# Will this change to a Trainium2 kernel pass its check?

The kernel runs 3 model parts in a row (starcoder3, gmlpb, pe) on the 8 cores of one Trainium2 chip. It is written with Tile and Bass and kept as a source tree under src/, which a build step joins into one file. The check builds it, runs it in the instruction-level simulator with the race detector on, and compares the outputs with a reference. The source before the change passes.

## The change

~~~diff
--- a/src/common/arena.py
+++ b/src/common/arena.py
@@ -9,7 +9,6 @@
     "beside": (5, 6, 7),
     "first_norm": (0, 1, 2, 3, 4),
     "queries": (2, 3, 4, 5, 6, 7),
-    "rotation": (0, 1),
     "turn_a": (1, 2, 3),
     "hidden": (0, 1, 2, 3, 4, 5),
     "sums_b": (6, 7),
--- a/src/common/weave.py
+++ b/src/common/weave.py
@@ -23,8 +23,10 @@
                 mixed[u] = att.out_credit[before.bank] = k.ACT.mark(k.act.copy(out, psum))
         yield i
     return mixed
-def run(k, name, att, banks, iterations, it, mix):
+def run(k, name, att, banks, iterations, it, mix, before=None):
     with section(k, name):
+        if before:
+            before()
         for _ in range(iterations):
             next(it)
         att.over()
--- a/src/pe/layer.py
+++ b/src/pe/layer.py
@@ -47,8 +47,7 @@
         send_parts(k, meet, [(t, j) for t in range(TILES) for j in range(COLS)])
         high[0].write()
         owned.base(k, 0, lambda cols: m["gm_y"][0:48, :])
-        k.rest.sums(1)
-        warm(k, 4, "pe_parts")
+        warm(k, 6, "pe_parts")
         with section(k, "pe_mid"):
             sums, turns, spare = Ring([0, 1]), Ring([2, 3]), Ring([4])
             ready = owned.collect_attention(k, sums)
@@ -59,8 +58,8 @@
             spare.over(k)
         table(k, ACT.Gelu_apprx_tanh)
         meet.gather_turned(m["pe_h2"][:], m["pe_h2_own"])
+        k.rest.sums(5)
         owned.base(k, 1, lambda cols: m["pe_x4"][:, cols])
-        k.rest.sums(4)
     outs = recv + [one.all[:] for one in high[1:]] + [half[:] for half in halves]
     with meeting(k, outs, refills=False) as meet:
         for one in high[1:]:
--- a/src/starcoder3/attend.py
+++ b/src/starcoder3/attend.py
@@ -29,7 +29,6 @@
         self.k, self.extra = k, []
         weights, turned = Ring([f"sc_p{i}" for i in range(3)]), Ring([f"sc_pT{i}" for i in range(3)])
         self.att = Attention(k, Ring(BANKS["scores"]), weights, turned, Ring(BANKS["turned"]), k.mem["small"])
-        queries.rotation.banks = self.att.banks
         self.banks = Ring(BANKS["beside"])
         self.parts = Parts(k, self.banks)
         self.queries = queries.jobs(self.banks)
@@ -45,12 +44,14 @@
         if t == 1:
             which = (range(3), range(3, 6), ())[late % HEADS]
         work = [lambda mixed, j=j: project(self.k, self.parts, t, j, mixed[t]) for j in which]
+        if late % HEADS == 0:
+            work = [lambda mixed: None] * len(work) + work
         return queries + work + [self.extra.pop(0) for _ in range(min(2, len(self.extra)))]
     def mixed_out(self, t):
         psum = self.k.bank(OUT)[:, 0 : P * HEADS].rearrange("q (h t) -> q h t", h=HEADS)
         return self.k.mem["sc_mix"][:, :, P * t : P * t + P], psum
-    def run(self, name, iterations):
-        run_woven(self.k, name, self.att, self.banks, iterations, self.it, "sc_mix")
+    def run(self, name, iterations, before=None):
+        run_woven(self.k, name, self.att, self.banks, iterations, self.it, "sc_mix", before)
 def send(k, meet, tiles):
     for t in tiles:
         meet.scatter_rows(k.mem[f"sc_recv{t}"][:], k.mem[f"sc_part{t}"][:])
--- a/src/starcoder3/layer.py
+++ b/src/starcoder3/layer.py
@@ -16,7 +16,7 @@
 def first_loads(k):
     k.stream.send(loads.rows(k))
     k.side_stream.send([loads.affine(k)])
-    k.stream.send([load for g in range(4) for load in loads.w_kv(k, g)])
+    k.stream.send([load for g in range(4) for load in loads.w_kv(k, g)], max_dma_last_dim=1536)
     k.stream.send([loads.w_q(k, g) for g in range(4)], max_dma_last_dim=2304)
 def other_vectors(k):
     name, dmas = k.vec.loads(1, gm_loads.vectors(k) + pe_loads.vectors(k))
@@ -40,16 +40,15 @@
         ln1.tables(k)
     k.stream.hold(["sc_h1B1"])
     k.stream.send(loads.residual(k))
-    k.stream.send([loads.w_o(k, h) for h in range(3)] + [loads.w_up(k, g) for g in range(2)])
+    k.stream.send([loads.w_o(k, h) for h in range(3)] + [loads.w_up(k, g) for g in range(3)])
     other_vectors(k)
     for c in (A, B):
         residual.add_bias(k, c, "b_o")
-    k.queries = q.Queries(k)
-    k.queries.run()
 def attention(k):
-    m, woven = k.mem, attend.Woven(k, k.queries)
+    queries = q.Queries(k)
+    m, woven = k.mem, attend.Woven(k, queries)
     outs = [m[f"sc_recv{t}"][:] for t in range(TILES)] + [m[f"sc_h2{c.name}{half}"][:] for c in (A, B) for half in range(2)]
-    woven.run("sc_att0", 5)
+    woven.run("sc_att0", 5, lambda: queries.run(woven.att))
     with meeting(k, outs) as meet:
         woven.run("sc_att0b", 3)
         attend.send(k, meet, [0])
@@ -59,7 +58,7 @@
         def sum_piece(mixed, j):
             residual.collect_piece(k, A, j, woven.banks)
         k.stream.hold(["sc_recv1"])
-        k.stream.send([loads.w_up(k, g) for g in range(2, 4)] + [loads.w_down(k, b) for b in range(3)])
+        k.stream.send([loads.w_up(k, 3)] + [loads.w_down(k, b) for b in range(3)])
         woven.run("sc_att1", 1)
         woven.extra = [lambda mixed, j=j: sum_piece(mixed, j) for j in range(COLS)]
         woven.parts.evacuate_by(("act",))
@@ -70,11 +69,12 @@
         woven.run("sc_att4", 1)
         parts = Parts(k, Ring(BANKS["rest"]), ("act",))
         def last_pieces(half):
-            attend.project(k, parts, TILES - 1, half)
+            for j in (range(2), range(2, 3))[half]:
+                attend.project(k, parts, TILES - 1, j)
             parts.banks.over(k)
         residual.turn_and_send(k, A, meet, BANKS["turn_a"], last_pieces)
         with section(k, "sc_att5"):
-            for j in range(2, COLS):
+            for j in range(3, COLS):
                 attend.project(k, parts, TILES - 1, j)
             parts.banks.over(k)
         attend.send(k, meet, range(3, TILES))
--- a/src/starcoder3/q.py
+++ b/src/starcoder3/q.py
@@ -1,5 +1,5 @@
 from src.common.arena import BANKS
-from src.common.order import Ring, section
+from src.common.order import Ring
 from src.common.rope import Rotation
 from src.common.rows import by_tile, natural
 from src.starcoder3.config import A, B, CHUNKS, HALF, HEADS, KT, P, PIECE, SCALE
@@ -15,7 +15,7 @@
 class Queries:
     def __init__(self, k):
         self.k, self.raws, self.begun = k, Ring([f"sc_raw{i}" for i in range(3)]), []
-        self.rotation = Rotation(k, "half_turn", self.raws, [f"sc_turn{i}" for i in range(4)], Ring(BANKS["rotation"]))
+        self.rotation = Rotation(k, "half_turn", self.raws, [f"sc_turn{i}" for i in range(4)], None)
         self.ready = {}
     def start(self, head, c, product):
         k, psum = self.k, self.k.bank(bank_of(head, c))[:, 0 : c.size]
@@ -31,18 +31,22 @@
         m = self.k.mem
         raw, out, cos, sin = natural(m["sc_k_raw"][:], c.first, c.n), m["sc_kT"], m["sc_cos"], m["sc_sin"]
         self.ready["k", c] = self.rotation.finish(out[:, c.cols], raw, None, cos[:, c.cols], sin[:, c.cols], by_tile)
-    def run(self):
+    def run(self, att):
         k = self.k
-        with section(k, "sc_q"):
-            for head in range(HEADS):
-                products(k, head, A, range(HALF))
-            for head in range(HEADS):
-                k.over(self.start(head, A, products(k, head, A, range(HALF, KT))), bank_of(head, A))
-                if head:
-                    self.finish()
-            self.keys(A)
-            self.finish()
-            self.rotation.banks.over(k)
+        self.rotation.banks = att.scores
+        for head in range(HEADS):
+            products(k, head, A, range(HALF))
+        for head in range(HEADS):
+            point = self.start(head, A, products(k, head, A, range(HALF, KT)))
+            if head < 2:
+                att.banks.free(point, at=head)
+            else:
+                att.out_credit[BANKS["mixed"]] = point
+            if head:
+                self.finish()
+            else:
+                self.keys(A)
+        self.rotation.banks = att.banks
     def jobs(self, banks):
         def some(head, n):
             point = products(self.k, head, B, range(PIECE * n, PIECE * (n + 1)))
@@ -50,8 +54,8 @@
                 banks.free(self.start(head, B, point), at=head)
         order = [(0, 0), (0, 1), (1, 0)], [(1, 1), (2, 0), (2, 1)], [(0, 2), (0, 3)], [(1, 2), (1, 3)], [(2, 2), (2, 3)]
         jobs = [[lambda mixed, one=one: some(*one) for one in ones] for ones in order] + [[]]
-        for i in (3, 4, 5):
-            jobs[i].append(lambda mixed: self.finish())
-        jobs[4].append(lambda mixed: self.keys(B))
+        for i in (0, 3, 4, 5):
+            jobs[i].insert(0, lambda mixed: self.finish())
+        jobs[1].append(lambda mixed: self.keys(B))
         return jobs
 
~~~

## Review

The diff removes the "rotation" banks from arena.py and lets q.py's Rotation borrow att.scores and later att.banks. This look, from the name rotation in the diff, asks where else src uses rotation, BANKS or out_credit, so that each reader and writer of those PSUM banks can be followed.

~~~text
$ grep -rnE 'rotation|Rotation|BANKS|out_credit|OUT\b' src
src/starcoder3/layer.py:1:from src.common.arena import BANKS
src/starcoder3/layer.py:33:        k.side_stream.send([loads.bias_kv(k), loads.vectors(k), loads.rotation(k)])
src/starcoder3/layer.py:71:        parts = Parts(k, Ring(BANKS["rest"]), ("act",))
src/starcoder3/layer.py:75:        residual.turn_and_send(k, A, meet, BANKS["turn_a"], last_pieces)
src/starcoder3/layer.py:86:        residual.turn_and_send(k, B, meet, BANKS["turn_b"], lambda half: up.half_block(k, A, 1, 3 + half))
src/starcoder3/layer.py:96:        sums = Ring(BANKS["sums_b"])
src/starcoder3/layer.py:103:        parts = Parts(k, Ring(BANKS["low"]))
src/starcoder3/q.py:1:from src.common.arena import BANKS
src/starcoder3/q.py:3:from src.common.rope import Rotation
src/starcoder3/q.py:7:    return BANKS["queries"][head + HEADS * CHUNKS.index(chunk)]
src/starcoder3/q.py:18:        self.rotation = Rotation(k, "half_turn", self.raws, [f"sc_turn{i}" for i in range(4)], Ring(BANKS["rotation"]))
src/starcoder3/q.py:22:        _, point = self.rotation.start(psum, product, k.vec("sc_b_q", head), SCALE)
src/starcoder3/q.py:29:        self.ready[head, c] = self.rotation.finish(out, raw, point, cos, sin, at=at)
src/starcoder3/q.py:33:        self.ready["k", c] = self.rotation.finish(out[:, c.cols], raw, None, cos[:, c.cols], sin[:, c.cols], by_tile)
src/starcoder3/q.py:45:            self.rotation.banks.over(k)
src/starcoder3/rest.py:1:from src.common.arena import BANKS
src/starcoder3/rest.py:17:            parts = Parts(k, Ring(BANKS["rest"]), ("act",))
src/starcoder3/rest.py:32:            banks = Ring(BANKS["rest"])
src/starcoder3/up.py:1:from src.common.arena import BANKS
src/starcoder3/up.py:7:    m, bank = k.mem, BANKS["hidden"][b]
src/starcoder3/loads.py:19:def rotation(k):
src/starcoder3/attend.py:1:from src.common.arena import BANKS
src/starcoder3/attend.py:8:OUT = BANKS["mixed"]
src/starcoder3/attend.py:11:    n, bank = t - first + 1, OUT
src/starcoder3/attend.py:31:        self.att = Attention(k, Ring(BANKS["scores"]), weights, turned, Ring(BANKS["turned"]), k.mem["small"])
src/starcoder3/attend.py:32:        queries.rotation.banks = self.att.banks
src/starcoder3/attend.py:33:        self.banks = Ring(BANKS["beside"])
src/starcoder3/attend.py:50:        psum = self.k.bank(OUT)[:, 0 : P * HEADS].rearrange("q (h t) -> q h t", h=HEADS)
src/starcoder3/ln1.py:1:from src.common.arena import BANKS
src/starcoder3/ln1.py:24:        k.over(last, *BANKS["first_norm"])
src/starcoder3/ln1.py:34:        out.append(flip(k, BANKS["first_norm"][g], blocks, m["ident"][:], 16 * TILES))
src/pe/attend.py:1:from src.common.arena import BANKS
src/pe/attend.py:9:OUT = BANKS["mixed"]
src/pe/attend.py:11:    m, dims, bank = k.mem, slice(DIM * head, DIM * head + DIM), OUT
src/pe/attend.py:25:    att, banks = Attention(k, Ring(BANKS["scores"]), weights, turned, Ring(BANKS["turned"]), m["small"]), Ring(BANKS["beside"])
src/pe/attend.py:38:        return m["pe_mix"][:, P * t : P * t + P], k.bank(OUT)[:, 0:P]
src/pe/qkv.py:4:from src.common.rope import Rotation
src/pe/qkv.py:18:        rotation = Rotation(k, "pair_turn", raws, [f"pe_turn{i}" for i in range(4)], banks)
src/pe/qkv.py:22:            raw, point = rotation.start(psum, ready, k.vec(f"pe_b_{name}"), scale)
src/pe/qkv.py:32:            rotation.finish(m[f"pe_{name}"][:], raw, point, cos, sin, at=at)
(46 lines in all)
~~~

The result shows that q.py lines 7, 18, 22, 29, 33 and 45 and starcoder3/attend.py line 32 hold the query banks and rotation ring, and no out_credit is printed under src/starcoder3. This look, from q.py in the diff, asks how start, finish, keys and jobs order raws, turn tiles and banks.

~~~text
$ cat -n src/starcoder3/q.py | sed -n '1,60p'
1	from src.common.arena import BANKS
2	from src.common.order import Ring, section
3	from src.common.rope import Rotation
4	from src.common.rows import by_tile, natural
5	from src.starcoder3.config import A, B, CHUNKS, HALF, HEADS, KT, P, PIECE, SCALE
6	def bank_of(head, chunk):
7	    return BANKS["queries"][head + HEADS * CHUNKS.index(chunk)]
8	def products(k, head, c, tiles):
9	    m, out = k.mem, by_tile(k.bank(bank_of(head, c))[:, 0 : c.size])
10	    for kt in tiles:
11	        w = m[f"sc_wq{kt // PIECE}"][:, kt % PIECE, P * head : P * head + P]
12	        moving = natural(m[f"sc_h1{c.name}{kt // HALF}"][:, :, kt % HALF, :], 0, c.n)
13	        product = k.pe.matmul(out, w, moving, start=kt == 0, stop=kt == KT - 1)
14	    return k.PE.mark(product)
15	class Queries:
16	    def __init__(self, k):
17	        self.k, self.raws, self.begun = k, Ring([f"sc_raw{i}" for i in range(3)]), []
18	        self.rotation = Rotation(k, "half_turn", self.raws, [f"sc_turn{i}" for i in range(4)], Ring(BANKS["rotation"]))
19	        self.ready = {}
20	    def start(self, head, c, product):
21	        k, psum = self.k, self.k.bank(bank_of(head, c))[:, 0 : c.size]
22	        _, point = self.rotation.start(psum, product, k.vec("sc_b_q", head), SCALE)
23	        self.begun.append((head, c, self.raws.at, point))
24	        return point
25	    def finish(self):
26	        m, (head, c, at, point) = self.k.mem, self.begun.pop(0)
27	        out, cos, sin = m["sc_q"][:, head, c.cols], m["sc_cos"][:, c.cols], m["sc_sin"][:, c.cols]
28	        raw = m[self.raws.buffers[at]][:, 0 : c.size]
29	        self.ready[head, c] = self.rotation.finish(out, raw, point, cos, sin, at=at)
30	    def keys(self, c):
31	        m = self.k.mem
32	        raw, out, cos, sin = natural(m["sc_k_raw"][:], c.first, c.n), m["sc_kT"], m["sc_cos"], m["sc_sin"]
33	        self.ready["k", c] = self.rotation.finish(out[:, c.cols], raw, None, cos[:, c.cols], sin[:, c.cols], by_tile)
34	    def run(self):
35	        k = self.k
36	        with section(k, "sc_q"):
37	            for head in range(HEADS):
38	                products(k, head, A, range(HALF))
39	            for head in range(HEADS):
40	                k.over(self.start(head, A, products(k, head, A, range(HALF, KT))), bank_of(head, A))
41	                if head:
42	                    self.finish()
43	            self.keys(A)
44	            self.finish()
45	            self.rotation.banks.over(k)
46	    def jobs(self, banks):
47	        def some(head, n):
48	            point = products(self.k, head, B, range(PIECE * n, PIECE * (n + 1)))
49	            if n == 3:
50	                banks.free(self.start(head, B, point), at=head)
51	        order = [(0, 0), (0, 1), (1, 0)], [(1, 1), (2, 0), (2, 1)], [(0, 2), (0, 3)], [(1, 2), (1, 3)], [(2, 2), (2, 3)]
52	        jobs = [[lambda mixed, one=one: some(*one) for one in ones] for ones in order] + [[]]
53	        for i in (3, 4, 5):
54	            jobs[i].append(lambda mixed: self.finish())
55	        jobs[4].append(lambda mixed: self.keys(B))
56	        return jobs
~~~

The q.py lines show start and finish share Rotation, with raws.at naming the raw buffer; the diff moves head 2's finish out of run into jobs[0]. This look, from the imported name Rotation, asks what rope.py prints when its nonblank lines are listed.

~~~text
$ grep -rnE . src/common/rope.py
1:from src.common.kern import ACT, OP
2:class Rotation:
3:    def __init__(self, k, turn, raws, temps, banks):
4:        self.k, self.turn, self.raws, self.temps, self.banks = k, turn, raws, temps, banks
5:    def start(self, psum, ready, bias, scale):
6:        k = self.k
7:        raw = k.mem[self.raws.take(k.ACT)][:, 0 : psum.shape[-1]]
8:        k.ACT.wait(ready)
9:        return raw, k.ACT.mark(k.act.activation(raw, psum, ACT.Identity, bias=bias, scale=scale))
10:    def finish(self, out, raw, ready, cos, sin, view=lambda ap: ap, at=None):
11:        k, n = self.k, cos.shape[-1]
12:        bank = k.bank(self.banks.take(k.PE))[:, 0:n]
13:        k.PE.wait(ready)
14:        turned = k.PE.mark(k.pe.matmul(view(bank), k.mem[self.turn][:], raw, start=True, stop=True))
15:        self.temps = self.temps[2:] + self.temps[:2]
16:        t1, t2 = (k.mem[self.temps[i]][:, 0:n] for i in range(2))
17:        k.DVE.wait(ready)
18:        k.DVE.mark(k.dve.tensor_tensor(view(t1), raw, view(cos), OP.mult))
19:        k.DVE.wait(turned)
20:        free = k.DVE.mark(k.dve.tensor_tensor(t2, bank, sin, OP.mult))
21:        k.DVE.wait_own()
22:        self.banks.free(free)
23:        done = k.DVE.mark(k.dve.tensor_tensor(out, t1, t2, OP.add))
24:        if at is not None:
25:            self.raws.free([turned, free], at)
26:        return done
~~~

The q.py lines show that banks.free and the raw ring come from Ring, imported from src.common.order, as does section. This look, from that import, asks how Ring.take, free, over and credits record waits in order.py, and what entering or leaving a section does.

~~~text
$ cat -n src/common/order.py | sed -n '1,80p'
1	from contextlib import contextmanager
2	class Line:
3	    def __init__(self, k, engine, name):
4	        self.k, self.engine, self.count = k, engine, 0
5	        self.sem = k.tc.alloc_semaphore(name)
6	    def mark(self, instruction):
7	        instruction.then_inc(self.sem, 1)
8	        self.count += 1
9	        return self, self.count, self.k.section_id
10	    def wait(self, *points):
11	        for point in points:
12	            if isinstance(point, list):
13	                self.wait(*point)
14	            elif point and point[2] == self.k.section_id:
15	                self.engine.wait_ge(point[0].sem, point[1])
16	    def wait_own(self):
17	        self.engine.wait_ge(self.sem, self.count)
18	class Ring:
19	    def __init__(self, buffers):
20	        self.buffers, self.credit, self.turn, self.at = list(buffers), [None] * len(buffers), 0, 0
21	    def take(self, writer):
22	        self.at = self.turn % len(self.buffers)
23	        self.turn += 1
24	        writer.wait(self.credit[self.at])
25	        return self.buffers[self.at]
26	    def free(self, points, at=None):
27	        self.credit[self.at if at is None else at] = points
28	    def over(self, k):
29	        for name, points in zip(self.buffers, self.credit):
30	            if points:
31	                k.over(points, name)
32	@contextmanager
33	def section(k, name):
34	    k.section_id += 1
35	    for line in k.lines:
36	        line.count = 0
37	    k.touched, k.listed, k.users, done = {}, {}, {}, {}
38	    with k.tc.tile_critical(name=name, done=done):
39	        yield
40	        unnamed = set(k.users) - {tensor[:].tensor.name for tensor in k.touched.values()}
41	        assert not unnamed, f"{unnamed} not named in the section: Tile would wait for everything"
42	        for name, tensor in k.touched.items():
43	            points = k.listed.get(name) or k.ends(tensor)
44	            for point in points:
45	                done.setdefault((point[0].sem, point[1]), []).append(tensor[:])
46	        for line in k.lines:
47	            if line.count:
48	                done.setdefault((line.sem, line.count), [])
49	    k.touched = k.listed = None
~~~

Lines 10-26 of rope.py show each finish taking a bank and freeing it at its last index, and lines 14 and 24-28 of order.py show that points count within one section and that Ring.free without at frees the last index. This look, from the diff, asks how starcoder3/attend.py schedules queries, ready points and banks.

~~~text
$ cat -n src/starcoder3/attend.py | sed -n '1,62p'
1	from src.common.arena import BANKS
2	from src.common.attention import Attention, Tile
3	from src.common.order import Ring
4	from src.common.parts import Parts
5	from src.common.weave import run as run_woven
6	from src.common.weave import weave
7	from src.starcoder3.config import A, B, COLS, HEADS, P, TILES, WINDOW_TILES
8	OUT = BANKS["mixed"]
9	def query_tile(k, t, head, ready):
10	    m, first, chunk = k.mem, max(0, t - WINDOW_TILES + 1), A if t < B.first else B
11	    n, bank = t - first + 1, OUT
12	    return Tile(
13	        query=lambda: m["sc_q"][:, head, P * t : P * t + P],
14	        keys=lambda: m["sc_kT"][:, P * first : P * t + P],
15	        masks=[(n - 1, "causal")] + ([(0, "window")] if n == WINDOW_TILES else []),
16	        value=lambda j: m["sc_v"][:, first + j, :],
17	        n=n,
18	        out=lambda: k.bank(bank)[:, P * head : P * head + P],
19	        bank=bank,
20	        last=head == HEADS - 1,
21	        written=lambda: [ready[head, chunk], ready["k", chunk]],
22	    )
23	def project(k, parts, t, j, ready=None):
24	    m, cols = k.mem, slice(512 * j, 512 * j + 512)
25	    pairs = [(m["sc_mix"][:, h, P * t : P * t + P], m[f"sc_wo{h}"][:, cols]) for h in range(HEADS)]
26	    parts.group(f"sc_part{t}", m[f"sc_part{t}"][:, cols], pairs, ready)
27	class Woven:
28	    def __init__(self, k, queries):
29	        self.k, self.extra = k, []
30	        weights, turned = Ring([f"sc_p{i}" for i in range(3)]), Ring([f"sc_pT{i}" for i in range(3)])
31	        self.att = Attention(k, Ring(BANKS["scores"]), weights, turned, Ring(BANKS["turned"]), k.mem["small"])
32	        queries.rotation.banks = self.att.banks
33	        self.banks = Ring(BANKS["beside"])
34	        self.parts = Parts(k, self.banks)
35	        self.queries = queries.jobs(self.banks)
36	        steps = [query_tile(k, t, head, queries.ready) for t in range(TILES) for head in range(HEADS)]
37	        self.it = weave(k, self.att, steps, HEADS, self.mixed_out, self.pieces)
38	    def pieces(self, i):
39	        late = i - HEADS - 2
40	        queries = self.queries.pop(0) if self.queries else []
41	        if late < 0:
42	            return queries
43	        t, first = late // HEADS, 2 * (late % HEADS)
44	        which = range(first, first + 2)
45	        if t == 1:
46	            which = (range(3), range(3, 6), ())[late % HEADS]
47	        work = [lambda mixed, j=j: project(self.k, self.parts, t, j, mixed[t]) for j in which]
48	        return queries + work + [self.extra.pop(0) for _ in range(min(2, len(self.extra)))]
49	    def mixed_out(self, t):
50	        psum = self.k.bank(OUT)[:, 0 : P * HEADS].rearrange("q (h t) -> q h t", h=HEADS)
51	        return self.k.mem["sc_mix"][:, :, P * t : P * t + P], psum
52	    def run(self, name, iterations):
53	        run_woven(self.k, name, self.att, self.banks, iterations, self.it, "sc_mix")
54	def send(k, meet, tiles):
55	    for t in tiles:
56	        meet.scatter_rows(k.mem[f"sc_recv{t}"][:], k.mem[f"sc_part{t}"][:])
57	assert COLS == 6
~~~

Line 14 of order.py shows waits on points of another section are dropped, and run now puts the points that start returns into att.banks and att.out_credit, as the diff shows. This look, from the name Attention at starcoder3/attend.py line 31 and from weave.py in the diff, asks in which file Attention and the functions around it are defined.

~~~text
$ grep -rnE 'class Attention|def (over|scores|run|weave|woven|ends|bank|touch|listed|send|hold)\b|run_woven|import .*Attention' src
src/starcoder3/down.py:13:def send(k, meet, which, tiles):
src/starcoder3/kv.py:5:def run(k):
src/starcoder3/kv.py:31:def send(k, meet):
src/starcoder3/q.py:34:    def run(self):
src/starcoder3/rest.py:24:    def send(self, meet, tiles):
src/starcoder3/attend.py:2:from src.common.attention import Attention, Tile
src/starcoder3/attend.py:5:from src.common.weave import run as run_woven
src/starcoder3/attend.py:52:    def run(self, name, iterations):
src/starcoder3/attend.py:53:        run_woven(self.k, name, self.att, self.banks, iterations, self.it, "sc_mix")
src/starcoder3/attend.py:54:def send(k, meet, tiles):
src/starcoder3/ln1.py:7:def run(k):
src/starcoder3/ln1.py:54:def send(k, meet, chunk):
src/pe/layer.py:18:def run(k, before):
src/pe/attend.py:2:from src.common.attention import Attention, Tile
src/pe/attend.py:6:from src.common.weave import run as run_woven
src/pe/attend.py:22:def run(k, extra):
src/pe/attend.py:46:    run_woven(k, "pe_att", att, banks, HEADS * TILES + 3, everything(), "pe_mix")
src/pe/qkv.py:14:def run(k):
src/schedule.py:10:def run(k):
src/common/kern.py:33:    def touch(self, name, tensor):
src/common/kern.py:36:    def ends(self, tensor):
src/common/kern.py:41:    def over(self, points, *names):
src/common/kern.py:49:    def bank(self, i):
src/common/stream.py:6:    def hold(self, names):
src/common/stream.py:13:    def send(self, loads, **how):
src/common/order.py:28:    def over(self, k):
src/common/weave.py:2:def weave(k, att, steps, heads, mixed_out, pieces, act_turns=lambda i: i % 3 == 2):
src/common/weave.py:26:def run(k, name, att, banks, iterations, it, mix):
src/common/root.py:6:    def send(self, meet):
src/common/root.py:15:    def send(self, meet, i):
src/common/attention.py:7:class Attention:
src/common/attention.py:58:    def over(self):
src/common/exchange.py:29:    def over(self):
src/gmlpb/layer.py:49:def run(k):
~~~

The result places Attention at line 7 of src/common/attention.py, and line 21 of starcoder3/attend.py evaluates ready[head, chunk] in a lambda. This look, from that class, asks when written() is evaluated, and how scores, turned banks and out_credit are taken and freed across the iterations.

~~~text
$ cat -n src/common/attention.py | sed -n '1,68p'
1	from src.common.flip import flip
2	from src.common.softmax import exponent, scale_rows
3	class Tile:
4	    def __init__(self, query, keys, masks, value, n, out, bank, last, written=lambda: None):
5	        self.query, self.keys, self.masks, self.value, self.n = query, keys, masks, value, n
6	        self.out, self.bank, self.last, self.written = out, bank, last, written
7	class Attention:
8	    def __init__(self, k, scores, weights, turned, banks, small):
9	        self.k, self.scores, self.weights, self.turned, self.banks, self.small = k, scores, weights, turned, banks, small
10	        self.count, self.out_credit, self.last = 0, {}, {}
11	        self.outs = set()
12	    def begin(self, tile):
13	        k, width, keys = self.k, 128 * tile.n, tile.keys()
14	        scores = k.bank(self.scores.take(k.PE))[:, 0:width]
15	        view = scores if len(keys.shape) == 2 else scores.rearrange("q (t c p) -> q t c p", c=8, p=16)
16	        k.PE.wait(tile.written())
17	        last = k.pe.matmul(view, tile.query(), keys, start=True, stop=not tile.masks)
18	        for i, (at, mask) in enumerate(tile.masks):
19	            cols = scores[:, 128 * at : 128 * at + 128]
20	            last = k.pe.matmul(cols, k.mem["ident"][:], k.mem[mask][:], start=False, stop=i == len(tile.masks) - 1)
21	        tile.slot, at = self.count % len(self.weights.buffers), 2 * (self.count % 8)
22	        self.count += 1
23	        top, tile.total = self.small[:, at : at + 1], lambda: self.small[:, at + 1 : at + 2]
24	        free = self.weights.credit[tile.slot]
25	        tile.exp = exponent(k, self.p(tile), scores, top, tile.total(), k.PE.mark(last), free)
26	        self.scores.free(tile.exp)
27	        self.last[self.weights.buffers[tile.slot]] = tile.exp
28	    def p(self, tile):
29	        return self.k.mem[self.weights.buffers[tile.slot]][:, 0 : 128 * tile.n]
30	    def middle(self, tile):
31	        tile.scaled = scale_rows(self.k, self.p(tile), tile.total(), tile.exp)
32	        self.last[self.weights.buffers[tile.slot]] = tile.scaled
33	    def turn(self, tile, on_act):
34	        k, p = self.k, self.p(tile)
35	        bank = self.banks.take(k.PE)
36	        k.PE.wait(tile.scaled)
37	        blocks = [p[:, 128 * j : 128 * j + 128] for j in range(tile.n)]
38	        view, turned = flip(k, bank, blocks, k.mem["ident"][:], 128)
39	        self.weights.credit[tile.slot] = self.last[self.weights.buffers[tile.slot]] = turned
40	        line, copy = (k.ACT, k.act.copy) if on_act else (k.DVE, k.dve.tensor_copy)
41	        tile.turned = self.turned.take(line)
42	        tile.turned_at = self.turned.at
43	        line.wait(turned)
44	        tile.ready = line.mark(copy(self.pT(tile), view))
45	        self.banks.free(tile.ready)
46	        self.last[tile.turned] = tile.ready
47	    def pT(self, tile):
48	        return self.k.mem[tile.turned][:, 0 : 128 * tile.n].rearrange("p (n w) -> p n w", w=128)
49	    def product(self, tile):
50	        k, pT = self.k, self.pT(tile)
51	        k.PE.wait(tile.ready, self.out_credit.get(tile.bank))
52	        self.outs.add(tile.bank)
53	        for j in range(tile.n):
54	            last = k.pe.matmul(tile.out(), tile.value(j), pT[:, j, :], start=j == 0, stop=j == tile.n - 1)
55	        tile.done = k.PE.mark(last)
56	        self.turned.credit[tile.turned_at] = self.last[tile.turned] = tile.done
57	        return tile.done
58	    def over(self):
59	        self.scores.over(self.k)
60	        self.banks.over(self.k)
61	        for name, point in self.last.items():
62	            self.k.over(point, name)
~~~

Line 16 of attention.py evaluates written() at begin, so ready[2, A] needs finish before that step; line 51 waits out_credit before each product. Still open are banks 2-4 versus scores, turned and mixed, the pieces order, w_up slot 2 and rest.sums. This look, from arena.py in the diff, asks which banks these names hold.

~~~text
$ cat -n src/common/arena.py | sed -n '1,80p'
1	import math
2	from concourse import mybir
3	from src.stages import WHEN
4	SLAB = 207 * 1024
5	BANKS = {
6	    "scores": (0, 1),
7	    "turned": (2, 3),
8	    "mixed": 4,
9	    "beside": (5, 6, 7),
10	    "first_norm": (0, 1, 2, 3, 4),
11	    "queries": (2, 3, 4, 5, 6, 7),
12	    "rotation": (0, 1),
13	    "turn_a": (1, 2, 3),
14	    "hidden": (0, 1, 2, 3, 4, 5),
15	    "sums_b": (6, 7),
16	    "turn_b": (0, 1, 6, 7),
17	    "low": (4, 5, 6),
18	    "rest": (6, 7),
19	}
20	class Placed:
21	    def __init__(self, name, handle, touch):
22	        self.name, self.handle, self.touch, self.shape = name, handle, touch, handle.shape
23	    def __getitem__(self, key):
24	        self.touch(self.name, self.handle)
25	        return self.handle[key]
26	class Arena:
27	    def __init__(self, nc, touch):
28	        self.nc, self.touch = nc, touch
29	        self.base = -(-nc.sbuf_base // 32) * 32
30	        nc.alloc_sbuf_tensor("arena", [128, SLAB], mybir.dt.uint8)
31	        self.placed, self.tensors = [], {}
32	    def place(self, name, shape, dtype, offset, life):
33	        size, life = math.prod(shape[1:]) * mybir.dt.size(dtype), (WHEN[life[0]], WHEN[life[1]])
34	        assert offset % 32 == 0 and offset + size <= SLAB, (name, offset, size)
35	        for other, at, length, lives in self.placed:
36	            apart = at + length <= offset or offset + size <= at or lives[1] < life[0] or life[1] < lives[0]
37	            assert apart, f"{name} {offset, size, life} meets {other} {at, length, lives}"
38	        self.placed.append((name, offset, size, life))
39	        handle = self.nc.alloc_sbuf_tensor_at(name, list(shape), dtype, offset=self.base + offset)
40	        self.tensors[name] = Placed(name, handle, self.touch)
41	    def __getitem__(self, name):
42	        return self.tensors[name]
~~~

Lines 6-11 of arena.py place head 0-2 of chunk A in banks 2, 3, 4, apart from scores 0 and 1. Line 36 lets two tiles share bytes when their declared lives do not meet, so use outside a declared life could share bytes. Which lives and offsets carry w_up group 2, wq and h1?

~~~text
$ grep -rnE 'WHEN|STAGES|sc_wu|sc_w_up|sc_raw|sc_turn|sc_pT?\{|sc_wq|"sc_h1|sc_h1\{|sc_h2|sc_mix|sc_k_raw|sc_wo|sc_res|sc_att|sc_x' src
src/stages.py:1:STAGES = """start sc_ln1 sc_kv sc_q sc_att sc_collectA sc_upA sc_upB gm_0 gm_1
src/stages.py:3:WHEN = {name: i for i, name in enumerate(STAGES)}
src/starcoder3/down.py:19:    residual = [(shifted(k, c.rows, 16 * c.first, ROWS), m[f"sc_x1{c.name}"][:, cols]) for c in CHUNKS]
src/starcoder3/down.py:25:    x1 = m[f"sc_x1{chunk.name}"]
src/starcoder3/layer.py:27:    outs = [m[f"sc_h1{c.name}{half}"][:] for c in CHUNKS for half in range(2)] + [m["sc_k_raw"][:], m["sc_v"][:]]
src/starcoder3/layer.py:41:    k.stream.hold(["sc_h1B1"])
src/starcoder3/layer.py:51:    outs = [m[f"sc_recv{t}"][:] for t in range(TILES)] + [m[f"sc_h2{c.name}{half}"][:] for c in (A, B) for half in range(2)]
src/starcoder3/layer.py:52:    woven.run("sc_att0", 5)
src/starcoder3/layer.py:54:        woven.run("sc_att0b", 3)
src/starcoder3/layer.py:56:        woven.run("sc_att0c", 2)
src/starcoder3/layer.py:58:        woven.run("sc_att0d", 1)
src/starcoder3/layer.py:63:        woven.run("sc_att1", 1)
src/starcoder3/layer.py:66:        woven.run("sc_att2", 2)
src/starcoder3/layer.py:68:        woven.run("sc_att3", 2)
src/starcoder3/layer.py:70:        woven.run("sc_att4", 1)
src/starcoder3/layer.py:76:        with section(k, "sc_att5"):
src/starcoder3/layer.py:91:    k.stream.hold(["sc_h2B1"])
src/starcoder3/kv.py:15:                    out, own = psum[:, w, 16 * c.first : 16 * c.first + c.rows], m[f"sc_h1{c.name}_own{kt // HALF}"]
src/starcoder3/kv.py:34:    meet.scatter(m["sc_k_raw"][:], m["sc_k_dup"][:].rearrange("q s t -> q (s t)"), "R q (S t) -> S q R t")
src/starcoder3/q.py:11:        w = m[f"sc_wq{kt // PIECE}"][:, kt % PIECE, P * head : P * head + P]
src/starcoder3/q.py:12:        moving = natural(m[f"sc_h1{c.name}{kt // HALF}"][:, :, kt % HALF, :], 0, c.n)
src/starcoder3/q.py:17:        self.k, self.raws, self.begun = k, Ring([f"sc_raw{i}" for i in range(3)]), []
src/starcoder3/q.py:18:        self.rotation = Rotation(k, "half_turn", self.raws, [f"sc_turn{i}" for i in range(4)], Ring(BANKS["rotation"]))
src/starcoder3/q.py:32:        raw, out, cos, sin = natural(m["sc_k_raw"][:], c.first, c.n), m["sc_kT"], m["sc_cos"], m["sc_sin"]
src/starcoder3/plan.py:10:        at(f"sc_x1{c.name}", [c.rows, WIDTH], BF16, s + 6144 * i, ("start", "end"))
src/starcoder3/plan.py:16:        at(f"sc_h2A_own{h}", [128, HALF, A.rows], BF16, places["bias0"] + 2048 + 768 * h, ("sc_collectA", "sc_upA"))
src/starcoder3/plan.py:18:        at(f"sc_h2B_own{h}", [128, HALF, B.rows], BF16, own, ("sc_collectA", "sc_upA"))
src/starcoder3/plan.py:19:        at(f"sc_h2A{h}", [128, 8, HALF, A.rows], BF16, RA + 6400 * h, ("sc_collectA", "sc_upA"))
src/starcoder3/plan.py:20:        at(f"sc_h2B{h}", [128, 8, HALF, B.rows], BF16, RA + 12800 + 9216 * h, ("sc_collectA", "sc_upB"))
src/starcoder3/plan.py:27:        part = ("sc_collectA" if t == 4 else "sc_att", "sc_att" if t < 2 else "sc_collectA")
src/starcoder3/plan.py:29:        at(f"sc_recv{t}", [128, WIDTH], BF16, RC + SLOT * t, ("sc_att", "sc_collectA"))
src/starcoder3/plan.py:43:        at(f"sc_wq{g}", [128, 6, 384], BF16, RE + 4608 * g, ("start", "sc_q"))
src/starcoder3/plan.py:44:        at(f"sc_wup{g}", [128, 6, 768], BF16, RD + 9216 * g, ("start", "sc_upB"))
src/starcoder3/plan.py:46:        at(f"sc_wo{h}", [128, WIDTH], BF16, RF + SLOT * h, ("start", "sc_collectA"))
src/starcoder3/plan.py:48:        base, first = (RE, "sc_att") if b < 3 else (RF, "sc_upA")
src/starcoder3/plan.py:51:    at("sc_x_0", [ROWS, WIDTH // 2], BF16, RC, ("start", "sc_ln1"))
src/starcoder3/plan.py:52:    at("sc_x_1", [ROWS, WIDTH // 2], BF16, RB + 4 * SLOT, ("start", "sc_ln1"))
src/starcoder3/plan.py:57:        at(f"sc_h1A_own{h}", [128, HALF, A.rows], BF16, own + 768 * h, ("start", "sc_kv"))
src/starcoder3/plan.py:58:        at(f"sc_h1B_own{h}", [128, HALF, B.rows], BF16, own + 1536 + 1152 * h, ("start", "sc_kv"))
src/starcoder3/plan.py:59:        at(f"sc_h1A{h}", [128, 8, HALF, A.rows], BF16, RA + 6400 * h, ("start", "sc_q"))
(81 lines in all)
~~~

Line 44 of plan.py gives every sc_wup group a life from start to sc_upB, so arena's check keeps group 2 apart; line 43 places sc_wq at RE. This look, from plan.py, asks who lies at the bytes of sc_raw, sc_turn, softmax tiles, sc_mix and h1 around the merged section.

~~~text
$ cat -n src/starcoder3/plan.py | sed -n '8,87p'
8	    first_norm(at)
9	    for i, c in enumerate(CHUNKS):
10	        at(f"sc_x1{c.name}", [c.rows, WIDTH], BF16, s + 6144 * i, ("start", "end"))
11	    s += 12288
12	    at("sc_bias_kv", [4, P], BF16, s, ("start", "sc_kv"))
13	    places = {"bias0": s, "att": s + 4096, "mix": s + 16640, "h2own": s + 20480, "end": s + 24320}
14	    attention(at, places)
15	    for h in range(2):
16	        at(f"sc_h2A_own{h}", [128, HALF, A.rows], BF16, places["bias0"] + 2048 + 768 * h, ("sc_collectA", "sc_upA"))
17	        own = places["end"] + 3200 if h else places["h2own"] + 2560
18	        at(f"sc_h2B_own{h}", [128, HALF, B.rows], BF16, own, ("sc_collectA", "sc_upA"))
19	        at(f"sc_h2A{h}", [128, 8, HALF, A.rows], BF16, RA + 6400 * h, ("sc_collectA", "sc_upA"))
20	        at(f"sc_h2B{h}", [128, 8, HALF, B.rows], BF16, RA + 12800 + 9216 * h, ("sc_collectA", "sc_upB"))
21	    at("sc_temp2", [128, PIECE * B.rows], F32, places["att"] + 11392, ("sc_collectA", "sc_upA"))
22	    at("sc_hidA", [128, UP_BLOCKS, 256], BF16, places["att"], ("sc_upA", "gm_1"))
23	    at("sc_hidB", [128, UP_BLOCKS, 384], BF16, places["att"] + 3072, ("sc_upA", "pe_in"))
24	    at("sc_n2A", [A.rows, WIDTH], BF16, RB, ("sc_collectA", "sc_collectA"))
25	    at("sc_n2B", [48, WIDTH], BF16, RB + SLOT, ("sc_collectA", "sc_upA"))
26	    for t in range(TILES):
27	        part = ("sc_collectA" if t == 4 else "sc_att", "sc_att" if t < 2 else "sc_collectA")
28	        at(f"sc_part{t}", [128, WIDTH], BF16, RB + SLOT * t, part)
29	        at(f"sc_recv{t}", [128, WIDTH], BF16, RC + SLOT * t, ("sc_att", "sc_collectA"))
30	        at(f"sc_low_part{t}", [128, 512], BF16, RB + SLOT * t, ("sc_upB", "gm_0"))
31	        at(f"sc_low_recv{t}", [128, 512], BF16, RC + SLOT * t, ("sc_upA", "gm_0"))
32	        at(f"sc_high_part{t}", [128, 512 * (COLS - 1)], BF16, RB + SLOT * t + 1024, ("gm_0", "pe_in"))
33	        at(f"sc_high_recv{t}", [128, 512 * (COLS - 1)], BF16, RD + 5120 * t, ("gm_0", "end"))
34	    at("sc_affine", [128, 4, KT], F32, places["end"] + 2560, ("start", "sc_upA"))
35	    at("vec_rows1", [128, 128], BF16, places["end"] + 2944, ("start", "sc_upA"))
36	    at("sc_affine_raw", [4 * PIECES, P * PIECE], BF16, RC + 4 * SLOT + 1280, ("start", "sc_ln1"))
37	    at("sc_y0", [ROWS, 512], BF16, places["end"], ("gm_0", "end"))
38	    return places
39	def weights(at):
40	    for g in range(4):
41	        at(f"sc_wk{g}", [128, 6, 256], BF16, RB + SLOT * g, ("start", "sc_kv"))
42	        at(f"sc_wv{g}", [128, 6, 256], BF16, RB + SLOT * g + 3072, ("start", "sc_kv"))
43	        at(f"sc_wq{g}", [128, 6, 384], BF16, RE + 4608 * g, ("start", "sc_q"))
44	        at(f"sc_wup{g}", [128, 6, 768], BF16, RD + 9216 * g, ("start", "sc_upB"))
45	    for h in range(HEADS):
46	        at(f"sc_wo{h}", [128, WIDTH], BF16, RF + SLOT * h, ("start", "sc_collectA"))
47	    for b in range(UP_BLOCKS):
48	        base, first = (RE, "sc_att") if b < 3 else (RF, "sc_upA")
49	        at(f"sc_wdown{b}", [128, WIDTH], BF16, base + SLOT * (b % 3), (first, "gm_1"))
50	def first_norm(at):
51	    at("sc_x_0", [ROWS, WIDTH // 2], BF16, RC, ("start", "sc_ln1"))
52	    at("sc_x_1", [ROWS, WIDTH // 2], BF16, RB + 4 * SLOT, ("start", "sc_ln1"))
53	    at("sc_temp1", [128, PIECE * B.rows], F32, RC + 4 * SLOT + 3072, ("start", "sc_ln1"))
54	    at("sc_n", [ROWS, WIDTH], BF16, RC + SLOT, ("start", "sc_ln1"))
55	    own = RC + 2 * SLOT
56	    for h in range(2):
57	        at(f"sc_h1A_own{h}", [128, HALF, A.rows], BF16, own + 768 * h, ("start", "sc_kv"))
58	        at(f"sc_h1B_own{h}", [128, HALF, B.rows], BF16, own + 1536 + 1152 * h, ("start", "sc_kv"))
59	        at(f"sc_h1A{h}", [128, 8, HALF, A.rows], BF16, RA + 6400 * h, ("start", "sc_q"))
60	        at(f"sc_h1B{h}", [128, 8, HALF, B.rows], BF16, RA + 12800 + 9216 * h, ("start", "sc_att"))
61	    at("sc_v_own", [128, 2, ROWS], BF16, RC + 2 * SLOT + 3840, ("start", "sc_kv"))
62	    at("sc_k_dup", [128, 8, ROWS], BF16, RC + 2 * SLOT + 4352, ("start", "sc_kv"))
63	    at("sc_v_dup", [ROWS, 8, 128], BF16, RC + 3 * SLOT, ("start", "sc_kv"))
64	    at("sc_rot_raw", [128, 2, TILES, 64], BF16, RC + 3 * SLOT + 2048, ("start", "sc_ln1"))
65	    at("vec_rows0", [128, 128], BF16, RC + 3 * SLOT + 4608, ("start", "sc_q"))
66	def attention(at, places):
67	    s = places["att"]
68	    at("sc_q", [128, HEADS, TOKENS], BF16, s, ("sc_q", "sc_att"))
69	    at("sc_kT", [128, TOKENS], BF16, s + 3840, ("sc_q", "sc_att"))
70	    at("sc_v", [128, TILES, 128], BF16, s + 5120, ("sc_kv", "sc_att"))
71	    for i in range(3):
72	        at(f"sc_p{i}", [128, 512], BF16, s + 6400 + 1024 * i, ("sc_att", "sc_att"))
73	        at(f"sc_pT{i}", [128, 512], BF16, s + 9472 + 1024 * i, ("sc_att", "sc_att"))
74	    for i in range(3):
75	        at(f"sc_raw{i}", [128, 384], BF16, RB + 4 * SLOT + 768 * i, ("sc_q", "sc_att"))
76	    for i in range(4):
77	        at(f"sc_turn{i}", [128, 384], BF16, RB + 4 * SLOT + 2304 + 768 * i, ("sc_q", "sc_att"))
78	    at("sc_k_raw", [128, 8, ROWS], BF16, places["bias0"] + 1024, ("start", "sc_att"))
79	    at("sc_mix", [128, HEADS, TOKENS], BF16, places["mix"], ("sc_att", "sc_collectA"))
80	    at("sc_cos", [128, TOKENS], BF16, places["h2own"], ("start", "sc_att"))
81	    at("sc_sin", [128, TOKENS], BF16, places["h2own"] + 1280, ("start", "sc_att"))
~~~

Lines 59-60 and 72-81 of plan.py keep sc_p, sc_pT, sc_raw, sc_turn and h1 in separate byte ranges. This look, from weave.py in the diff, asks in which order begin, pieces, product and the mix copy run, and whether padded pieces all run.

~~~text
$ cat -n src/common/weave.py | sed -n '1,40p'
1	from src.common.order import section
2	def weave(k, att, steps, heads, mixed_out, pieces, act_turns=lambda i: i % 3 == 2):
3	    mixed, n = {}, len(steps)
4	    for i in range(n + 2):
5	        work = list(pieces(i))
6	        for following in ([steps[0]] if i == 0 else []) + steps[i + 1 : i + 2]:
7	            att.begin(following)
8	        if i < n:
9	            att.middle(steps[i])
10	        for piece in work[: len(work) // 2]:
11	            piece(mixed)
12	        if 0 < i <= n:
13	            att.turn(steps[i - 1], act_turns(i))
14	        for piece in work[len(work) // 2 :]:
15	            piece(mixed)
16	        if i > 1:
17	            before = steps[i - 2]
18	            done = att.product(before)
19	            if before.last:
20	                u = (i - 2) // heads
21	                out, psum = mixed_out(u)
22	                k.ACT.wait(done)
23	                mixed[u] = att.out_credit[before.bank] = k.ACT.mark(k.act.copy(out, psum))
24	        yield i
25	    return mixed
26	def run(k, name, att, banks, iterations, it, mix):
27	    with section(k, name):
28	        for _ in range(iterations):
29	            next(it)
30	        att.over()
31	        banks.over(k)
32	        ends = [(line, line.count, k.section_id) for line in (k.PE, k.ACT) if line.count]
33	        k.over(ends, mix, *(bank for bank in att.outs if bank in k.touched))
~~~

Weave lines 5-7, 10-15 show step 2 begins at i=1 after jobs[0] finishes head 2; all padded pieces run, and mixed[t] exists at i=3t+4. Still open are rest.sums and turn_and_send. This look, from k.rest.sums in the diff, asks in rest.py what each sums count consumes and writes.

~~~text
$ cat -n src/starcoder3/rest.py | sed -n '1,60p'
1	from src.common.arena import BANKS
2	from src.common.order import Ring, section
3	from src.common.parts import Parts
4	from src.common.root import Output
5	from src.starcoder3 import down
6	from src.starcoder3.config import A, B, COLS, TILES
7	PIECES = COLS - 1
8	class Rest:
9	    def __init__(self, k, gaps):
10	        self.k, self.gaps, self.made, self.sent, self.summed, self.turn = k, gaps, 0, 0, 0, 0
11	    def fill(self, gap):
12	        k, groups = self.k, range(self.made, min(self.made + self.gaps[gap], PIECES * TILES))
13	        if not groups:
14	            return
15	        self.turn += 1
16	        with section(k, f"sc_rest{self.turn}"):
17	            parts = Parts(k, Ring(BANKS["rest"]), ("act",))
18	            for g in groups:
19	                down.group(k, parts, g // PIECES, 1 + g % PIECES)
20	            parts.banks.over(k)
21	        self.made = groups.stop
22	    def buffers(self, tiles):
23	        return [self.k.mem[f"sc_high_recv{t}"][:] for t in tiles]
24	    def send(self, meet, tiles):
25	        assert tiles.stop * PIECES <= self.made
26	        down.send(self.k, meet, "high", tiles)
27	        self.sent = tiles.stop
28	    def sums(self, n):
29	        k, steps = self.k, range(self.summed, self.summed + n)
30	        assert self.sent >= (A.n if steps.stop <= PIECES else TILES)
31	        with section(k, f"sc_sums{self.summed}"):
32	            banks = Ring(BANKS["rest"])
33	            for i in steps:
34	                down.high_rows(k, (A, B)[i // PIECES], 1 + i % PIECES, banks)
35	            banks.over(k)
36	        self.summed = steps.stop
37	    def pieces(self, n):
38	        steps = range(self.summed, self.summed + n)
39	        self.summed = steps.stop
40	        return [lambda banks, i=i: down.high_rows(self.k, (A, B)[i // PIECES], 1 + i % PIECES, banks) for i in steps]
41	    def output(self, tiles):
42	        k = self.k
43	        chunk = A if tiles.start < B.first else B
44	        def rows(t):
45	            first = 16 * (t - chunk.first)
46	            return k.mem[f"sc_x1{chunk.name}"][first : first + 16, 512:]
47	        out = k.outs[0][128 * tiles.start : 128 * tiles.stop, 512:]
48	        return Output(k, f"y0_high{tiles.start}", rows, 512 * PIECES, out, tiles)
~~~

The rest.py lines show that sums(n) advances summed by n and uses banks 6 and 7 in its own section, so sums(1) plus sums(4) covers the same pieces as sums(5). Left open: turn_and_send, stream, w_kv's split and the exchange in pe/layer.py were not read. Does the changed kernel pass?

## Verdict

1. The change merges sc_q into sc_att0, borrows attention rings for rotation, moves head 2's finish into jobs[0], and shifts loads, sums and projections.
2. PSUM: a section border separated query banks 2, 3, 4 from attention (q.py 36-45). Now the ACT points enter att.banks credits 0 and 1 and out_credit[4]; head 2's finish waits on credit 0 (rope.py 12), attention.py 35 on credit 1, and attention.py 51 on out_credit[4]. Rotation takes and frees each bank inside finish (rope.py 12-22).
3. Readiness: begin waits for written() (attention.py 16). Step 2 begins at i=1, after jobs[0] (weave.py 5-15). B's heads finish at i=3, 4, 5, and keys(B) at i=1, before steps 6, 7, 8 begin at i=5, 6, 7. begun and the raw ring keep their order.
4. SBUF: plan.py 59-60 and 71-81 keep h1, raw, turn and softmax bytes apart within sc_att0. sc_part4 follows the last raw use at i=5. sc_wup2 lives from start (line 44), so loading it earlier meets no other declared tile.
5. Padding delays projections only; mixed[t] exists at i=3t+4, before i=3t+5.
6. last_pieces yields columns 0-2 and sc_att5 3-5, if turn_and_send calls halves 0 and 1, which remains unread. Sums 1+4 equals 5 in banks 6 and 7 (rest.py 28-36).
7. Heaviest risk is step 2, and it is closed. Still open: stream order, w_kv's descriptor split and pe/layer.py's exchange order; these likely hold.

Forecast: passes.

## The check

~~~text
tile_stack_starcoder3_gmlpb_pe.py: 50 modules, 1948 lines
Relative error of output 0 in the simulator: 5.286e-03
Relative error of output 1 in the simulator: 7.846e-03
Relative error of output 2 in the simulator: 8.342e-03
1 passed
~~~

## What the pass rests on

The run passed, so step 2 held. In the changed kernel, finish's own PE.wait(ready) (rope.py 13) may already cover the banks, leaving the written() wait as the border's replacement. This look asks where lib/concourse has the name RaceCondition.

~~~text
$ grep -rnE 'RaceCondition|uninitialized|potentially conflicting' lib/concourse
(library or docs, not printed)
~~~

The grep pointed to race_detector.pyi 41-54 for the race classes, but did not show which check speaks first. This look, from run in the q.py hunk, asks which scores bank each prologue finish takes, and so whether begin of step 0 waits for head 0's final add through any credit other than written().

~~~text
$ cat -n src/starcoder3/q.py | sed -n '30,62p'
30	    def keys(self, c):
31	        m = self.k.mem
32	        raw, out, cos, sin = natural(m["sc_k_raw"][:], c.first, c.n), m["sc_kT"], m["sc_cos"], m["sc_sin"]
33	        self.ready["k", c] = self.rotation.finish(out[:, c.cols], raw, None, cos[:, c.cols], sin[:, c.cols], by_tile)
34	    def run(self, att):
35	        k = self.k
36	        self.rotation.banks = att.scores
37	        for head in range(HEADS):
38	            products(k, head, A, range(HALF))
39	        for head in range(HEADS):
40	            point = self.start(head, A, products(k, head, A, range(HALF, KT)))
41	            if head < 2:
42	                att.banks.free(point, at=head)
43	            else:
44	                att.out_credit[BANKS["mixed"]] = point
45	            if head:
46	                self.finish()
47	            else:
48	                self.keys(A)
49	        self.rotation.banks = att.banks
50	    def jobs(self, banks):
51	        def some(head, n):
52	            point = products(self.k, head, B, range(PIECE * n, PIECE * (n + 1)))
53	            if n == 3:
54	                banks.free(self.start(head, B, point), at=head)
55	        order = [(0, 0), (0, 1), (1, 0)], [(1, 1), (2, 0), (2, 1)], [(0, 2), (0, 3)], [(1, 2), (1, 3)], [(2, 2), (2, 3)]
56	        jobs = [[lambda mixed, one=one: some(*one) for one in ones] for ones in order] + [[]]
57	        for i in (0, 3, 4, 5):
58	            jobs[i].insert(0, lambda mixed: self.finish())
59	        jobs[1].append(lambda mixed: self.keys(B))
60	        return jobs
~~~

Lines 36-48 of q.py show keys, head 0 and head 1 taking scores banks 0, 1, 0, so begin of step 0 takes bank 1 and its credit is head 0's sine product, before the final add. Does dropping the written() wait for chunk A's queries alone expose that add?

The sc_q section border used to order DVE's writes of chunk A's sc_q before PE's score matmuls. In the merged section, ready[head, A] in written() takes its place (attention.py 16). The scores credit reaches only the sine product (rope.py 20-22), one DVE instruction before the add that writes sc_q. Without the wait, the step 0 score matmul reads head 0's sc_q unordered with that add. Failure should be a data race; if the read comes early enough, the uninitialized check likely speaks instead. The keys wait and chunk B stay.

~~~diff
--- a/src/starcoder3/attend.py
+++ b/src/starcoder3/attend.py
@@ -18,7 +18,7 @@
         out=lambda: k.bank(bank)[:, P * head : P * head + P],
         bank=bank,
         last=head == HEADS - 1,
-        written=lambda: [ready[head, chunk], ready["k", chunk]],
+        written=lambda: [chunk is not A and ready[head, chunk], ready["k", chunk]],
     )
 def project(k, parts, t, j, ready=None):
     m, cols = k.mem, slice(512 * j, 512 * j + 512)
~~~

The build should succeed and the run should stop with a RaceCondition on sc_q between DVE's tensor_tensor add and PE's score matmul in sc_att0; a report of uninitialized bytes in sc_q is the less likely outcome.

~~~text
tile_stack_starcoder3_gmlpb_pe.py: 50 modules, 1948 lines
E   concourse.bass_interp.WorkerRaceCondition: Worker process crashed during simulation: 1 (exit code 1), 2 (exit code 1), 3 (exit code 1), 4 (exit code 1), 5 (exit code 1), 6 (exit code 1), 7 (exit code 1), 8 (exit code 1)
E   Worker 1 raised bass_rust.RaceCondition: Single-core race (core 0)
E   READ(timed_kernel/sc_q_154) without proper synchronization with prior op WRITE(timed_kernel/sc_q_154) which is DVE instruction #37, but this READ is only synchronized with DVE instructions through #36.
E   Prior Instruction I-992 : DVE TensorTensor wait:S[dve_line]>=31 out=[dt.bfloat16@timed_kernel/sc_q_154_set:[[1920, 128], [1, 256]]] in=[dt.bfloat16@timed_kernel/sc_turn0_166_set:[[384, 128], [1, 256]], dt.bfloat16@timed_kernel/sc_turn1_167_set:[[384, 128], [1, 256]]] op=AluOpType.add  update:S[dve_line]++1 layer=timed_kernel
E   Current Instruction I-1018 :  PE Matmult wait:S[dve_line]>=29 out=[dt.float32@bank1_set:[[512, 128], [1, 128]]] in=[dt.bfloat16@timed_kernel/sc_kT_155_set:[[640, 128], [1, 128]], dt.bfloat16@timed_kernel/sc_q_154_set:[[1920, 128], [1, 128]]] start_tensor_calc=True stop_tensor_calc=False tile_size=(128, 128) tile_position=(0, 0)  layer=timed_kernel
E   Prior WRITE AP: PhysicalAccessPattern(ap=[[1920, 128], [1, 256]], offset=0, dtype=dt.bfloat16, dynamic_ap_info=None, memref='timed_kernel/sc_q_154', memsetref='timed_kernel/sc_q_154_set', shape_register=None, bass_ap=None)
E   Current READ AP: PhysicalAccessPattern(ap=[[1920, 128], [1, 128]], offset=0, dtype=dt.bfloat16, dynamic_ap_info=None, memref='timed_kernel/sc_q_154', memsetref='timed_kernel/sc_q_154_set', shape_register=None, bass_ap=None)
E   Shadow view of prior WRITE:548
E   Shadow view of current READ:556
E   Prior Instruction Traceback:
E     File "test_sim_stack_starcoder3_gmlpb_pe.py", line 1161, in test_tile_stack_starcoder3_gmlpb_pe
E       _rtest()
E     File "test_sim_stack_starcoder3_gmlpb_pe.py", line 867, in test_tile_stack_starcoder3_gmlpb_pe
E       _ret = tile_stack_starcoder3_gmlpb_pe_kernel(tc, ins, outs)
E     File "src/main.py:7, in tile_stack_starcoder3_gmlpb_pe_kernel
E       schedule__run(common_kern__Kern(tc, ins, outs))
E     File "src/schedule.py:17, in schedule__run
E       schedule__program(k)
E     File "src/schedule.py:25, in schedule__program
E       starcoder3_layer__attention(k)
E     File "src/starcoder3/layer.py:51, in starcoder3_layer__attention
E       woven.run("sc_att0", 5, lambda: queries.run(woven.att))
E     File "src/starcoder3/attend.py:54, in run
E       common_weave__run(self.k, name, self.att, self.banks, iterations, self.it, "sc_mix", before)
E     File "src/common/weave.py:29, in common_weave__run
E       before()
E     File "src/starcoder3/layer.py:51, in <lambda>
E       woven.run("sc_att0", 5, lambda: queries.run(woven.att))
E     File "src/starcoder3/q.py:46, in run
E       self.finish()
E     File "src/starcoder3/q.py:29, in finish
E       self.ready[head, c] = self.rotation.finish(out, raw, point, cos, sin, at=at)
E     File "src/common/rope.py:23, in finish
E       done = k.DVE.mark(k.dve.tensor_tensor(out, t1, t2, common_kern__OP.add))
E     File "src/common/kern.py:18, in call
E       return method(*args, **kwargs)
E   Current Instruction Traceback:
E     File "test_sim_stack_starcoder3_gmlpb_pe.py", line 1161, in test_tile_stack_starcoder3_gmlpb_pe
E       _rtest()
E     File "test_sim_stack_starcoder3_gmlpb_pe.py", line 867, in test_tile_stack_starcoder3_gmlpb_pe
...
E     File "src/common/kern.py:18, in call
E       return method(*args, **kwargs)
E   caused by RuntimeError: in instruction I-1018: OpDebugInfo(OpDebugInfoData { op_name: None, tensorizer_id: None, filename: Some("tile_stack_starcoder3_gmlpb_pe.py"), lineno: Some(117), bass_funcname: Some("common_kern__Engine.__getattr__.<locals>.call"), kernel_name: Some("test_tile_stack_starcoder3_gmlpb_pe:timed_kernel"), 
E   (The other workers' errors are in this exception's `raised`, and on stderr.)
1 failed
~~~

## Why

In the merged section sc_att0, PE's first score matmul is ordered after DVE's add into sc_q by the point that finish returns: Queries.ready holds it, and Attention.begin waits for it through written(). Before the change, the sc_q section ended before attention began. With chunk A's query points taken out of written(), the run failed; worker 1 raised a RaceCondition: PE's read of sc_q, for a matmul into bank 1, was synchronized with DVE through #36, while the add was #37. The scores credit stops at the sine product, just before that add. The runs do not isolate the credits on banks 2, 3 and 4, the earlier sc_wup2 load or the moved sums. Here, score matmuls on chunk A's sc_q passed behind a section border or behind the ready wait; with both gone, step 0's matmul raced.

Read before the verdict: src/starcoder3/q.py:1-60, src/common/order.py:1-80, src/starcoder3/attend.py:1-62, src/common/attention.py:1-68, src/common/arena.py:1-80, src/starcoder3/plan.py:8-87, src/common/weave.py:1-40, src/starcoder3/rest.py:1-60.
